# Will this change to a Trainium2 kernel pass its check?

The kernel runs 3 model parts in a row (electra, cnx2, lstm) on the 8 cores of one Trainium2 chip. It is written with Tile and Bass and kept as a source tree under src/, which a build step joins into one file. The check builds it, runs it in the instruction-level simulator with the race detector on, and compares the outputs with a reference. The source before the change passes.

## The change

~~~diff
--- a/src/cnx2/output.py
+++ b/src/cnx2/output.py
@@ -1,3 +1,4 @@
+from src.common.clear import clear as clear_slots
 from src.common.matmul import copy
 from src.common.types import BF16, P
 from src.cnx2.config import CT, D, OWN
@@ -7,10 +8,13 @@
         k.nc.tensor.transpose(ps[:OWN, t * P : (t + 1) * P], k.sb("c_yT")[:, t, :], k.sb("ident")[:, :])
     copy(k, k.sb("c_y")[:, 0, :], ps[:OWN, :], act=True)
 def clear(k):
-    k.nc.gpsimd.memset(k.sb("c_y")[:, 1:, :], 0.0)
-def send(k):
+    clear_slots(k, k.sb("c_y")[:, 1:, :])
+def send(k, behind):
     y = k.sb("c_y")
+    k.nc.gpsimd.tensor_copy(k.sb("scrap")[:1, :1], behind[:1, :1])
     with k.exchange.open_rank0(lambda r: y[:] if r is None else y[:, r, :]) as send:
         send(y[:, 0, :])
+def store(k):
+    y = k.sb("c_y")
     k.nc.sync.dma_start(out=k.outs[1][:, :].rearrange("(r p) n -> p r n", p=OWN), in_=y[:])
 
--- /dev/null
+++ b/src/common/clear.py
@@ -0,0 +1,5 @@
+def clear(k, slots):
+    zeros = k.sb("zeros")[: slots.shape[0], :256]
+    flat = slots.rearrange("p r n -> p (r n)").rearrange("p (r n) -> p r n", n=zeros.shape[-1])
+    k.nc.scalar.copy(flat, zeros.unsqueeze(1).to_broadcast(list(flat.shape)))
+
--- a/src/electra/attention.py
+++ b/src/electra/attention.py
@@ -4,6 +4,7 @@
 from src.common.types import BANK_F32, BF16, F32, P
 from src.common.warm import spin
 from src.electra.config import E, FIRST, HALO, HEAD, NT, OWN, T, WIDE
+from src.electra.qkv import values
 HALF = T // 2
 def scores(k, i):
     s = k.ps(2 * (i % 2), [P, 2, BANK_F32], F32, "s")
@@ -36,14 +37,15 @@
 def attend(k):
     scores(k, 0)
     scores(k, 1)
+    values(k)
     normalize(k, 0)
     for i in range(NT):
-        turn(k, i)
         if i + 2 < NT:
             scores(k, i + 2)
+        turn(k, i)
         if i + 1 < NT:
             normalize(k, i + 1)
-        spin(k, 6 + (i + 1) % 2, 2)
+        spin(k, 6 + (i + 1) % 2, 1)
         mix(k, i)
     windows(k)
 
--- a/src/electra/output.py
+++ b/src/electra/output.py
@@ -1,3 +1,4 @@
+from src.common.clear import clear as clear_slots
 from src.common.matmul import copy
 from src.common.types import BF16, P
 from src.electra.config import D, FIRST, HALO, HEAD, KT, NR, OWN
@@ -7,13 +8,14 @@
         k.nc.tensor.transpose(ps[:NR, c * P : (c + 1) * P], k.sb("e_yT")[:, c, :], k.sb("ident")[:, :])
     copy(k, k.sb("e_y")[:NR, 0, :], ps[:NR, :], act=True)
 def clear(k):
-    k.nc.gpsimd.memset(k.sb("e_y")[:, 1:, :], 0.0)
+    clear_slots(k, k.sb("e_y")[:, 1:, :])
 def send(k, behind):
     y, n = k.sb("e_y"), HEAD + HALO + OWN
     k.nc.gpsimd.tensor_copy(k.sb("scrap")[:1, :1], behind[:1, :1])
     with k.exchange.open_rank0(lambda r: y[:n] if r is None else y[:n, r, :]) as send:
         send(y[:n, 0, :])
-    out = k.outs[0]
+def store(k):
+    y, n, out = k.sb("e_y"), HEAD + HALO + OWN, k.outs[0]
     k.nc.sync.dma_start(out=out[:FIRST, :].rearrange("(r p) n -> p r n", p=HEAD), in_=y[:HEAD])
     k.nc.sync.dma_start(out=out[FIRST:, :].rearrange("(r p) n -> p r n", p=OWN), in_=y[HEAD + HALO : n])
 
--- a/src/electra/plan.py
+++ b/src/electra/plan.py
@@ -7,10 +7,10 @@
 PIECES = 4
 SPANS = [
     *[Span(f"e_x{t}", (P, D), BF16, "begin", "e_qkv") for t in range(NT)],
-    Span("e_xT", (P, KT, T), BF16, "e_qkv", "e_qkv"),
+    Span("e_xT", (P, KT, T), BF16, "e_qkv", "e_attn"),
     Span("e_wqk", (P, KT, 2 * E), BF16, "begin", "e_qkv"),
-    Span("e_wv", (P, KT, E), BF16, "begin", "e_qkv"),
-    Span("e_brow", (1, 3 * E), BF16, "begin", "e_qkv"),
+    Span("e_wv", (P, KT, E), BF16, "begin", "e_attn"),
+    Span("e_brow", (1, 3 * E), BF16, "begin", "e_attn"),
     Span("e_qT", (E, T), BF16, "e_qkv", "e_attn"),
     Span("e_kT", (E, T), BF16, "e_qkv", "e_attn"),
     Span("e_v", (P, NT, E), BF16, "e_qkv", "e_attn"),
--- a/src/electra/qkv.py
+++ b/src/electra/qkv.py
@@ -20,7 +20,7 @@
         nc.vector.tensor_single_scalar(k.sb("e_qT")[:, c], qk[:E, h, :HALF], SCALE, ALU.mult)
         nc.scalar.activation(k.sb("e_kT")[:, c], qk[E:, h, :HALF], ACT.Copy)
 def values(k):
-    xT, row, ones, v = k.sb("e_xT"), k.sb("e_brow"), k.sb("ones"), k.ps(6, [P, NT, E], F32, "v")
+    xT, row, ones, v = k.sb("e_xT"), k.sb("e_brow"), k.sb("ones"), k.ps(7, [P, NT, E], F32, "v")
     for t in range(NT):
         r = slice(t * P, (t + 1) * P)
         pairs = [(xT[:, c, r], k.sb("e_wv")[:, c, :]) for c in range(KT)] + [(ones[:1, :P], row[:, 2 * E :])]
--- a/src/lstm/cell.py
+++ b/src/lstm/cell.py
@@ -12,7 +12,7 @@
     return hb
 def turn(k, step, hb):
     i = step % 2
-    ps, hs = k.ps(2 + i, [P, P], BF16, "hT"), k.sb(f"l_hs{i}")
+    ps, hs = k.ps(2, [P, P], BF16, "hT"), k.sb(f"l_hs{i}")
     k.nc.tensor.transpose(ps[:CU, :], hb[:, :], k.sb("ident")[:, :])
     k.nc.vector.tensor_copy(hs[:], ps[:CU, :])
     return hs
--- a/src/lstm/gates.py
+++ b/src/lstm/gates.py
@@ -1,27 +1,24 @@
 from src.common.types import F32, P
 from src.lstm.config import B, CH, CT, CU, GATES, KR, KT
 class Gates:
-    def __init__(self, k, step):
-        self.k, self.step = k, step
+    def __init__(self, k, step, x):
+        self.k, self.step, self.first = k, step, True
         self.ps = k.ps(step % 2, [P, GATES, CU], F32, "gates")
-        x, rows = k.sb("l_xT"), slice(step * B, (step + 1) * B)
         self.todo = [(k.sb("ones")[:1, :B], k.sb("l_bin"))]
-        self.todo += [(x[:, t % CT, rows], k.sb(f"l_win{t}")) for t in range(KT)]
-        self.first = True
+        self.todo += [(x(t % CT), k.sb(f"l_win{t}")) for t in range(KT)]
     def issue(self, x, w, stop=False):
         for j in range(CH):
             rhs = w[:, :, j::CH]
             out = self.ps[B * j : B * (j + 1), :, :]
             self.k.nc.tensor.matmul(out, x, rhs, start=self.first, stop=stop, tile_position=(0, B * j))
         self.first = False
-    def inputs(self, count=None):
+    def inputs(self, count=None, stop=False):
         count = len(self.todo) if count is None else count
-        for x, w in self.todo[:count]:
-            self.issue(x, w)
+        for i, (x, w) in enumerate(self.todo[:count]):
+            self.issue(x, w, stop=stop and i == count - 1)
         del self.todo[:count]
-    def state(self):
-        assert not self.todo
+    def state(self, stop=True):
         h = self.k.sb("l_h")
         for r in range(KR):
-            self.issue(h[:, self.step, r, :], self.k.sb(f"l_wback{r}"), stop=r == KR - 1)
+            self.issue(h[:, self.step, r, :], self.k.sb(f"l_wback{r}"), stop=stop and r == KR - 1)
 
--- a/src/lstm/mlp.py
+++ b/src/lstm/mlp.py
@@ -2,15 +2,15 @@
 from src.common.types import ACT, F32, P
 from src.lstm.config import FM, H, HT, Q, ROWS
 from src.lstm.plan import COLS, of, stream
-def up(k, c):
+def up(k, c, tiles=range(FM)):
     n, hid = of(k, c, "nTa"), of(k, c, "hid")
-    ps = k.ps(6, [P, FM, ROWS], F32, "mup")
-    for m in range(FM):
-        group(k, ps[:, m, :], [(k.sb(f"l_wmup{t // 3}")[:, t % 3, m * P : (m + 1) * P], n[:, :, t, :]) for t in range(HT)])
-        k.nc.scalar.activation(hid[:, m, :], ps[:, m, :], ACT.Relu, bias=COLS.col(k, "b_mup", m))
-def partial(k, c):
+    for m in tiles:
+        ps = k.ps(6 + m % 2, [P, ROWS], F32, "mup")
+        group(k, ps[:], [(k.sb(f"l_wmup{t // 3}")[:, t % 3, m * P : (m + 1) * P], n[:, :, t, :]) for t in range(HT)])
+        k.nc.scalar.activation(hid[:, m, :], ps[:], ACT.Relu, bias=COLS.col(k, "b_mup", m))
+def partial(k, c, parts=range(H // 512)):
     hid, ys = of(k, c, "hid"), of(k, c, "ys")
-    for n in range(H // 512):
+    for n in parts:
         cols = slice(n * 512, (n + 1) * 512)
         ps = k.ps((7, 4, 5)[n], [P, 512], F32, "mdown")
         group(k, ps[:], [(hid[:, m, :], k.sb(f"l_wmdown{m}")[:, cols]) for m in range(FM)])
--- a/src/lstm/norm.py
+++ b/src/lstm/norm.py
@@ -6,10 +6,13 @@
     zr, n, mv = of(k, c, "zr"), of(k, c, "n"), of(k, c, "mv")
     norms.finish(k, zr[:, :, ZP:], Q, EPS, mv)
     norms.apply(k, n[:].rearrange("p (r n) -> p r n", n=HS), zr[:, :, :ZP].bitcast(BF16), Q, mv)
+def turned(k, c):
+    norms.turned(k, (5, 6), of(k, c, "n"), HT - 2, Q, COLS.cols(k, "g_m"), COLS.cols(k, "b_m"), of(k, c, "nT"))
+def gather(k, c, port):
+    port.gather(of(k, c, "nT")[:], "R p t c -> S p R t c")
 def turn(k, c, port):
-    nT = of(k, c, "nT")
-    norms.turned(k, (5, 6), of(k, c, "n"), HT - 2, Q, COLS.cols(k, "g_m"), COLS.cols(k, "b_m"), nT)
-    port.gather(nT[:], "R p t c -> S p R t c")
+    turned(k, c)
+    gather(k, c, port)
 def open_turn(k, c):
     return k.exchange.open(of(k, c, "nTa")[:], stream=stream(c))
 
--- a/src/lstm/output.py
+++ b/src/lstm/output.py
@@ -1,6 +1,7 @@
+from src.common.clear import clear as clear_slots
 from src.common.matmul import copy, group
 from src.common.types import BF16, F32, P
-from src.lstm.config import HS, NN, NW, Q, ROWS, ZP
+from src.lstm.config import HS, NN, NW, PARTS, Q, ROWS, ZP
 from src.lstm.plan import of
 def open_rows(k, c):
     zr, banks = of(k, c, "zr"), []
@@ -21,14 +22,12 @@
 def rows(k, c):
     close_rows(k, c, open_rows(k, c))
 def clear(k):
-    k.nc.gpsimd.memset(k.sb("l_y")[:], 0.0)
-def open_send(k, c):
+    clear_slots(k, k.sb("l_y")[:])
+def open_send(k):
     y = k.sb("l_y")
-    return k.exchange.open_rank0(lambda r: y[:, c, :] if r is None else y[r * Q : (r + 1) * Q, c, :], stream=f"out{c % 2}")
-def store(k, c):
-    k.nc.sync.dma_start(out=k.outs[2][c * ROWS : (c + 1) * ROWS, :], in_=k.sb("l_y")[:, c, :])
-def send(k, c):
-    with open_send(k, c) as send:
-        send(k.sb("l_y")[:Q, c, :])
-    store(k, c)
+    return k.exchange.open_rank0(lambda r: y[:] if r is None else y[r * Q : (r + 1) * Q])
+def store(k):
+    for c in range(PARTS):
+        engine = k.nc.scalar if c == 1 else k.nc.sync
+        engine.dma_start(out=k.outs[2][c * ROWS : (c + 1) * ROWS, :], in_=k.sb("l_y")[:, c, :])
 
--- a/src/lstm/plan.py
+++ b/src/lstm/plan.py
@@ -33,7 +33,7 @@
     Span("l_iota", (P, CT, HS), F32, "c0_up", "c1_up"),
     Span("l_sel", (P, CT, HS), BF16, "c1_up", "l_out"),
     Span("l_c", (P, CU), F32, "l_begin", "l_recur"),
-    Span("l_xg", (P, CORES, CT, POS), BF16, "c1_down", "l_begin"),
+    Span("l_xg", (P, CORES, CT, POS), BF16, "c1_down", "l_recur"),
     Span("l_xT", (P, CT, T), BF16, "l_begin", "l_out"),
     Span("l_h", (P, STEPS + 1, KR, B), BF16, "c1_sum", "l_out"),
     *[Span(f"l_s{i}", (P, GATES, CU), F32, "l_begin", "l_recur") for i in range(2)],
@@ -69,16 +69,16 @@
         k.stream.load(wback, [(wback[:], w[:, r, :, bass.ds(k.pid * HS, HS)])], gate=gate)
 def load_small(k, gate):
     i, ld, mine = k.ins, k.stream.load, bass.ds(k.pid * HS, HS)
-    b, h0, c0, off, row = (k.sb("l_" + x) for x in ("bin", "h0", "c0", "off", "brow"))
-    ld(off, [(off[:], offsets(k)[bass.ds(k.pid, 1), :].partition_broadcast(P))], gate=gate)
+    b, h0, c0, row = (k.sb("l_" + x) for x in ("bin", "h0", "c0", "brow"))
     ld(b, [(b[:], i["lstm_b_in"][:].rearrange("(o g n) -> o g n", o=1, g=GATES)[:, :, mine])], gate=gate)
     ld(h0, [(h0[:], i["lstm_h0"][:, :])], gate=gate)
     ld(c0, [(c0[B * j : B * (j + 1), :], i["lstm_c0"][:, mine]) for j in range(4)], gate=gate)
     vec = lambda name: i[name][:].rearrange("(o n) -> o n", o=1)
     ld(row, [(row[:, :HS], vec("lstm_b_o")), (row[:, HS:], vec("lstm_b_mdown"))], gate=gate)
     COLS.load(k, {c: i[f"lstm_{c}"][:].rearrange("(t p) -> t p", p=P) for c in COLS.sizes}, gate=gate)
-def offsets(k):
-    return k.nc.inline_tensor(np.array([[HS * (r % 4)] for r in range(CORES)], np.float32), "l_offs")
+def load_offset(k, gate):
+    table, off = k.nc.inline_tensor(np.array([[HS * (r % 4)] for r in range(CORES)], np.float32), "l_offs"), k.sb("l_off")
+    k.stream.load(off, [(off[:], table[bass.ds(k.pid, 1), :].partition_broadcast(P))], gate=gate)
 def load_proj(k, gate):
     wo = k.sb("l_wo")
     k.stream.load(wo, [(wo[:], k.ins["lstm_w_o"][:, :].rearrange("(p r) n -> p r n", p=P))], gate=gate)
--- a/src/lstm/proj.py
+++ b/src/lstm/proj.py
@@ -4,7 +4,7 @@
 class Sums:
     def __init__(self, k, c):
         self.k, self.c = k, c
-        self.ps = k.ps(4, [P, HS], F32, "z")
+        self.ps = k.ps(3, [P, HS], F32, "z")
     def term(self, lhsT, rhs, start=False, stop=False):
         for t in range(PART):
             out = self.ps[B * t : B * (t + 1), :]
@@ -24,9 +24,11 @@
     k.nc.scalar.copy(z[:, :ZP].bitcast(BF16), ps[:])
     with k.exchange.open(of(k, c, "zr")[:], stream=stream(c)) as port:
         port.scatter(z[:], "R (S q) n -> S q R n", q=Q)
-def project(k, c):
+def open_part(k, c):
     sums = Sums(k, c)
     sums.inputs()
+    return sums
+def close_part(k, c, sums):
     sums.states()
     send(k, c, sums.ps)
 
--- a/src/lstm/recur.py
+++ b/src/lstm/recur.py
@@ -1,19 +1,24 @@
 from src.lstm.cell import turn, update
-from src.lstm.config import CH, CU, STEPS
+from src.lstm.config import B, CH, CU, STEPS
 from src.lstm.gates import Gates
 AHEAD = 9
-def run(k, load, between):
-    h = k.sb("l_h")
-    now = Gates(k, 0)
-    now.inputs()
+def first_gates(k):
+    got = k.sb("l_xg")
+    gates = Gates(k, 0, lambda t: got[:, 0, t, :B])
+    gates.state(stop=False)
+    return gates
+def run(k, now, load, between):
+    h, x = k.sb("l_h"), k.sb("l_xT")
     for step in range(STEPS):
         slot = h[:, step + 1].rearrange("p (a j) b -> p a (j b)", j=CH)
         with k.exchange.open(slot, stream="state") as port:
-            now.state()
+            now.state() if step else now.inputs(stop=True)
             load(step)
             hb = update(k, step, now.ps)
-            now = Gates(k, step + 1) if step + 1 < STEPS else None
-            if now:
+            now = None
+            if step + 1 < STEPS:
+                rows = slice((step + 1) * B, (step + 2) * B)
+                now = Gates(k, step + 1, lambda t, rows=rows: x[:, t, rows])
                 now.inputs(AHEAD)
             hs = turn(k, step, hb)
             port.gather(hs[:], "R (p a) c -> S (R p) a c", a=CU // 16)
--- a/src/lstm/tail.py
+++ b/src/lstm/tail.py
@@ -1,56 +1,71 @@
-from src.cnx2 import output as c_output
 from src.common.warm import spin
 from src.lstm import mlp, norm, output, plan, proj
 from src.lstm.config import Q
-def turn(k, c):
-    with norm.open_turn(k, c) as port:
-        norm.turn(k, c, port)
-def down(k, c):
-    with mlp.open_down(k, c) as port:
-        mlp.down(k, c, port)
-AFTER = {
-    4: [(proj.project, 0)],
-    5: [(norm.normalize, 0)],
-    6: [(turn, 0)],
-    7: [(mlp.up, 0)],
-    8: [(down, 0), (proj.project, 1)],
-    9: [(norm.normalize, 1)],
-    10: [(output.rows, 0), (turn, 1), (output.send, 0)],
-}
-LOADS = {i: (plan.load_up, i) for i in range(4)} | {4 + m: (plan.load_down, m) for m in range(3)}
-def load(k, step):
-    if step in LOADS:
-        f, i = LOADS[step]
-        f(k, k.stream.gate(), i)
-def between(k, step):
-    if step == 1:
-        c_output.send(k)
-    for stage, c in AFTER.get(step, ()):
-        stage(k, c)
-def rest(k):
-    sums = proj.Sums(k, 2)
-    sums.inputs()
-    mlp.up(k, 1)
-    sums.states()
-    proj.send(k, 2, sums.ps)
-    with norm.open_turn(k, 2) as port:
-        mlp.partial(k, 1)
-        spin(k, 4, 4)
-        norm.normalize(k, 2)
-        norm.turn(k, 2, port)
-    with mlp.open_down(k, 1) as port:
-        mlp.scatter(k, 1, port)
-    with mlp.open_down(k, 2) as port:
-        spin(k, 4, 6)
-        mlp.up(k, 2)
-        mlp.down(k, 2, port)
-    output.rows(k, 1)
-    banks = output.open_rows(k, 2)
-    with output.open_send(k, 1) as send:
-        send(k.sb("l_y")[: Q, 1, :])
-    output.store(k, 1)
-    with output.open_send(k, 2) as send:
-        output.close_rows(k, 2, banks)
-        send(k.sb("l_y")[: Q, 2, :])
-    output.store(k, 2)
+class Tail:
+    def __init__(self, k):
+        self.k, self.sums = k, {}
+    def open_proj(self, c):
+        self.sums[c] = proj.open_part(self.k, c)
+    def close_proj(self, c):
+        proj.close_part(self.k, c, self.sums.pop(c))
+    def turn(self, c):
+        with norm.open_turn(self.k, c) as port:
+            norm.turn(self.k, c, port)
+    def between(self, step):
+        k = self.k
+        if step == 3:
+            self.open_proj(0)
+        elif step == 4:
+            self.close_proj(0)
+        elif step == 5:
+            norm.normalize(k, 0)
+        elif step == 6:
+            self.turn(0)
+        elif step == 7:
+            mlp.up(k, 0, (0, 1))
+        elif step == 8:
+            mlp.up(k, 0, (2,))
+            self.open_proj(1)
+        elif step == 9:
+            self.close_proj(1)
+            mlp.partial(k, 0, (0,))
+        elif step == 10:
+            norm.normalize(k, 1)
+            mlp.partial(k, 0, (1, 2))
+            with mlp.open_down(k, 0) as port:
+                mlp.scatter(k, 0, port)
+        elif step == 11:
+            self.open_proj(2)
+            norm.turned(k, 1)
+    def load(self, step):
+        k = self.k
+        if step < 4:
+            plan.load_up(k, k.stream.gate(), step)
+        elif step < 7:
+            plan.load_down(k, k.stream.gate(), step - 4)
+    def rest(self):
+        k, y = self.k, self.k.sb("l_y")
+        with norm.open_turn(k, 1) as port:
+            norm.gather(k, 1, port)
+        output.rows(k, 0)
+        self.close_proj(2)
+        with norm.open_turn(k, 2) as port:
+            mlp.up(k, 1)
+            norm.normalize(k, 2)
+            mlp.partial(k, 1, (0,))
+            norm.turn(k, 2, port)
+        mlp.partial(k, 1, (1, 2))
+        with mlp.open_down(k, 1) as port:
+            mlp.scatter(k, 1, port)
+        with mlp.open_down(k, 2) as port:
+            mlp.up(k, 2)
+            mlp.partial(k, 2)
+            mlp.scatter(k, 2, port)
+        output.rows(k, 1)
+        banks = output.open_rows(k, 2)
+        with output.open_send(k) as send:
+            spin(k, 2, 4)
+            output.close_rows(k, 2, banks)
+            send(y[:Q, :, :])
+        output.store(k)
 
--- a/src/schedule.py
+++ b/src/schedule.py
@@ -4,7 +4,8 @@
 from src.common.types import ACT, ALL
 from src.common.warm import spin
 from src.electra import attention, ffn, output as e_output, plan as e_plan, proj, qkv
-from src.lstm import begin, output as l_output, plan as l_plan, recur, tail
+from src.lstm import begin, output as l_output, plan as l_plan, recur
+from src.lstm.tail import Tail
 def specs():
     return {**e_plan.specs(ALL), **c_plan.specs(ALL), **l_plan.specs(ALL)}
 def spans():
@@ -20,14 +21,11 @@
     attention.prepare(k)
     e_plan.load_residual(k)
     e_output.clear(k)
-    c_output.clear(k)
-    l_output.clear(k)
     spin(k, 7, 7)
     k.stage("e_qkv")
     qkv.transpose_x(k)
     spin(k, 7, 3)
     qkv.project(k)
-    qkv.values(k)
     k.stage("e_attn")
     with k.exchange.open(k.sb("e_mixT")[:]) as port:
         attention.attend(k)
@@ -49,13 +47,16 @@
 LOADS = {
     "begin": (
         lambda k, g: l_plan.load_input(k, g, range(5)),
-        lambda k, g: l_plan.load_state(k, g, range(5, 12)),
+        lambda k, g: l_plan.load_offset(k, g),
     ),
     "up": (
         lambda k, g: l_plan.load_input(k, g, range(5, 12)),
+        lambda k, g: l_plan.load_state(k, g, range(4, 12)),
+    ),
+    "down": (
+        lambda k, g: l_plan.load_state(k, g, range(4)),
         lambda k, g: [l_plan.load_small(k, g), l_plan.load_proj(k, g)],
     ),
-    "down": (lambda k, g: l_plan.load_state(k, g, range(5)), lambda k, g: None),
 }
 def block(k, b):
     ex, loads = k.exchange.open, {name: lambda g, f=f: f[b](k, g) for name, f in LOADS.items()}
@@ -71,12 +72,15 @@
         conv.residual(k)
         taps.bias(k, 1)
         taps.build(k, 1, range(4))
+    c_output.clear(k) if b == 0 else l_output.clear(k)
     spin(k, 7, 18)
     with ex(k.sb(f"c{b}_sums")[:]) as port:
         k.stage(f"c{b}_up")
         up.run(k, b, loads["up"])
         if b == 0:
             begin.count(k)
+        else:
+            e_output.store(k)
         grn.run(k, b, port)
     if b:
         begin.select(k)
@@ -106,15 +110,19 @@
     begin.double_gate(k, ["l_bin", *[f"l_wback{r}" for r in range(12)]])
     begin.first_state(k)
     l_plan.COLS.build(k, 7)
-    spin(k, 6, 8)
+    k.stage("l_recur")
+    gates = recur.first_gates(k)
+    spin(k, 6, 5)
     begin.take_input(k)
-    k.stage("l_recur")
-    recur.run(k, lambda step: tail.load(k, step), lambda step: tail.between(k, step))
+    c_output.send(k, k.sb("l_xg")[:, 0, 0, :])
+    c_output.store(k)
+    tail = Tail(k)
+    recur.run(k, gates, tail.load, tail.between)
     k.stage("l_out")
-    tail.rest(k)
+    tail.rest()
 def run(k):
     e = mybir.EngineType
-    with k.tc.manual_schedule(engines={e.PE, e.Activation, e.DVE, e.Pool}):
+    with k.tc.manual_schedule(engines={e.PE, e.Activation, e.DVE, e.Pool, e.SP}):
         electra(k)
         cnx2(k)
         lstm(k)
~~~

## Review

The diff changes the PSUM banks, the SBUF spans and the exchange order of the LSTM tail, and adds two store calls and changes one spin count in src/schedule.py. In which order do the stages, loads and clears stand there before the change, and which helper modules carry them?

~~~text
$ cat -n src/schedule.py | sed -n '1,80p'
1	from concourse import mybir
2	from src.cnx2 import conv, down, grn, output as c_output, plan as c_plan, taps, total, up
3	from src.common import consts
4	from src.common.types import ACT, ALL
5	from src.common.warm import spin
6	from src.electra import attention, ffn, output as e_output, plan as e_plan, proj, qkv
7	from src.lstm import begin, output as l_output, plan as l_plan, recur, tail
8	def specs():
9	    return {**e_plan.specs(ALL), **c_plan.specs(ALL), **l_plan.specs(ALL)}
10	def spans():
11	    return [*consts.SPANS, *e_plan.SPANS, *c_plan.SPANS, *l_plan.SPANS]
12	def electra(k):
13	    e_plan.load_first(k)
14	    consts.build(k)
15	    begin.pick(k)
16	    e_plan.load_rest(k)
17	    for b in range(2):
18	        c_plan.load_params(k, b)
19	    c_plan.load_mask(k)
20	    attention.prepare(k)
21	    e_plan.load_residual(k)
22	    e_output.clear(k)
23	    c_output.clear(k)
24	    l_output.clear(k)
25	    spin(k, 7, 7)
26	    k.stage("e_qkv")
27	    qkv.transpose_x(k)
28	    spin(k, 7, 3)
29	    qkv.project(k)
30	    qkv.values(k)
31	    k.stage("e_attn")
32	    with k.exchange.open(k.sb("e_mixT")[:]) as port:
33	        attention.attend(k)
34	        port.scatter(k.sb("e_mix")[:], "R (p a) S c -> S (R p) a c", a=4)
35	    k.nc.scalar.preload_act_table(ACT.Gelu_apprx_tanh)
36	    k.stage("e_proj")
37	    e_plan.COLS.build(k, 6)
38	    ps = proj.open_sums(k)
39	    c_plan.COLS[0].build(k, 7)
40	    spin(k, 5, 12)
41	    proj.project(k, ps)
42	    k.stage("e_ffn")
43	    y = ffn.ffn(k, {0: lambda g: c_plan.load_weights(k, 0, g), 8: lambda g: c_plan.load_weights(k, 1, g)})
44	    taps.build(k, 0)
45	    taps.bias(k, 0)
46	    k.stage("e_out")
47	    ffn.finish(k, y)
48	    conv.take(k)
49	LOADS = {
50	    "begin": (
51	        lambda k, g: l_plan.load_input(k, g, range(5)),
52	        lambda k, g: l_plan.load_state(k, g, range(5, 12)),
53	    ),
54	    "up": (
55	        lambda k, g: l_plan.load_input(k, g, range(5, 12)),
56	        lambda k, g: [l_plan.load_small(k, g), l_plan.load_proj(k, g)],
57	    ),
58	    "down": (lambda k, g: l_plan.load_state(k, g, range(5)), lambda k, g: None),
59	}
60	def block(k, b):
61	    ex, loads = k.exchange.open, {name: lambda g, f=f: f[b](k, g) for name, f in LOADS.items()}
62	    with ex(k.sb(f"c{b}_hTa")[:]) as port:
63	        k.stage(f"c{b}_conv")
64	        loads["begin"](k.stream.gate())
65	        if b == 0:
66	            down.prepare(k)
67	        conv.run(k, b, port)
68	    if b == 0:
69	        c_plan.COLS[1].build(k, 6)
70	        e_output.rows(k)
71	        conv.residual(k)
72	        taps.bias(k, 1)
73	        taps.build(k, 1, range(4))
74	    spin(k, 7, 18)
75	    with ex(k.sb(f"c{b}_sums")[:]) as port:
76	        k.stage(f"c{b}_up")
77	        up.run(k, b, loads["up"])
78	        if b == 0:
79	            begin.count(k)
80	        grn.run(k, b, port)
~~~

Lines 26 to 80 of src/schedule.py gave part of the old stage order, with the three clears at lines 22 to 24 and the helper modules in lines 2 to 7. The diff moves k.ps in src/lstm/proj.py to bank 3. Which lines in src/ take PSUM banks, and where is ps itself defined?

~~~text
$ grep -rnE '\bps\(|def (ps|sb|stage|open|open_rank0|gate)\b|\"zeros\"|scrap' src
src/electra/proj.py:9:        self.k, self.ps = k, [k.ps(b, [P, HALF], F32, name) for b in banks]
src/electra/output.py:5:    ps = k.ps(6, [P, D], BF16, "y0")
src/electra/output.py:13:    k.nc.gpsimd.tensor_copy(k.sb("scrap")[:1, :1], behind[:1, :1])
src/electra/attention.py:9:    s = k.ps(2 * (i % 2), [P, 2, BANK_F32], F32, "s")
src/electra/attention.py:18:    t = k.ps(4 + i % 2, [P, NT, P], BF16, "pT")
src/electra/attention.py:23:    o, pT = k.ps(6 + i % 2, [E, P], F32, "o"), k.sb(f"e_pT{i % 2}")
src/electra/ffn.py:10:    h = k.ps(2 + m % 4, [P, NR], F32, "h")
src/electra/qkv.py:9:        ps, x = k.ps(t % 4, [P, KT, P], F32, "xT"), k.sb(f"e_x{t}")
src/electra/qkv.py:14:    qk = k.ps(4, [P, 2, BANK_F32], F32, "qk")
src/electra/qkv.py:23:    xT, row, ones, v = k.sb("e_xT"), k.sb("e_brow"), k.sb("ones"), k.ps(6, [P, NT, E], F32, "v")
src/cnx2/down.py:9:        ps = k.ps(t, [P, T], F32, "down")
src/cnx2/grn.py:8:    ps = k.ps(6, [P, 1], F32, "size")
src/cnx2/grn.py:18:    tot = k.ps(7, [P, CORES], F32, "sizes")
src/cnx2/output.py:5:    ps = k.ps(7, [P, D], BF16, "y1")
src/cnx2/total.py:6:    ps = k.ps(6, [P, CT, cols], F32, "total")
src/cnx2/conv.py:25:    diag, banks = k.sb(f"c{b}_diag"), [k.ps(h, [P, HALF], F32, "conv") for h in range(2)]
src/cnx2/up.py:8:        ps = k.ps(3 + m, [P, T], F32, "up")
src/common/params.py:20:        ps = k.ps(bank, [P, self.rows], BF16, f"{self.name}_t")
src/common/transpose.py:3:    ps, ident = k.ps(bank, [P, len(which), rows], BF16, name), k.sb("ident")
src/common/warm.py:3:    z, ps = k.sb("zeros"), k.ps(bank, [P, BANK_F32], F32, "spin")
src/common/arena.py:44:    def stage(self, name):
src/common/stream.py:7:    def gate(self):
src/common/consts.py:6:    Span("zeros", (P, 512), BF16, "begin", LAST),
src/common/consts.py:12:    Span("scrap", (1, 1), BF16, "begin", LAST),
src/common/consts.py:16:    v.memset(k.sb("zeros")[:], 0.0)
src/common/exchange.py:20:    def open(self, dst, stream=None):
src/common/exchange.py:24:    def open_rank0(self, dst, stream="out"):
src/common/kernel.py:16:    def stage(self, name):
src/common/kernel.py:18:    def sb(self, name):
src/common/kernel.py:20:    def ps(self, first, shape, dtype, name):
src/lstm/gates.py:6:        self.ps = k.ps(step % 2, [P, GATES, CU], F32, "gates")
src/lstm/proj.py:7:        self.ps = k.ps(4, [P, HS], F32, "z")
src/lstm/output.py:8:        ps = k.ps((4, 5, 6, 7)[n], [P, NW], F32, "last")
src/lstm/mlp.py:7:    ps = k.ps(6, [P, FM, ROWS], F32, "mup")
src/lstm/mlp.py:15:        ps = k.ps((7, 4, 5)[n], [P, 512], F32, "mdown")
src/lstm/cell.py:15:    ps, hs = k.ps(2 + i, [P, P], BF16, "hT"), k.sb(f"l_hs{i}")
src/lstm/begin.py:16:    ps = k.ps(6, [P, KR, B], BF16, "h0T")
~~~

The grep gave the complete list of k.ps calls in src/: src/lstm/proj.py:7 takes bank 4 before the change, src/lstm/output.py:8 picks banks 4 to 7 by index, and ps is defined at src/common/kernel.py:20. Which rows and which banks does src/lstm/output.py:8 hold open, and which bytes of l_y does each copy write?

~~~text
$ cat -n src/lstm/output.py | sed -n '1,34p'
1	from src.common.matmul import copy, group
2	from src.common.types import BF16, F32, P
3	from src.lstm.config import HS, NN, NW, Q, ROWS, ZP
4	from src.lstm.plan import of
5	def open_rows(k, c):
6	    zr, banks = of(k, c, "zr"), []
7	    for n in range(NN):
8	        ps = k.ps((4, 5, 6, 7)[n], [P, NW], F32, "last")
9	        bias = k.sb("l_brow")[:, HS + n * NW : HS + (n + 1) * NW]
10	        group(k, ps[:Q, :], [(k.sb("ones")[:1, :Q], bias)], stop=False)
11	        z = zr[:, 2 * n : 2 * n + 2, :ZP].bitcast(BF16)
12	        group(k, ps[:Q, :].rearrange("p (r n) -> p r n", n=HS), [(k.sb("ident")[:Q, :Q], z)], start=False, stop=False)
13	        banks.append(ps)
14	    return banks
15	def close_rows(k, c, banks):
16	    y, out = of(k, c, "yr"), k.sb("l_y")
17	    for n, ps in enumerate(banks):
18	        cols = slice(n * NW, (n + 1) * NW)
19	        group(k, ps[:Q, :], [(k.sb("l_pick")[:], y[:, cols])], start=False)
20	        copy(k, out[:Q, c, cols], ps[:Q, :], act=n % 2)
21	def rows(k, c):
22	    close_rows(k, c, open_rows(k, c))
23	def clear(k):
24	    k.nc.gpsimd.memset(k.sb("l_y")[:], 0.0)
25	def open_send(k, c):
26	    y = k.sb("l_y")
27	    return k.exchange.open_rank0(lambda r: y[:, c, :] if r is None else y[r * Q : (r + 1) * Q, c, :], stream=f"out{c % 2}")
28	def store(k, c):
29	    k.nc.sync.dma_start(out=k.outs[2][c * ROWS : (c + 1) * ROWS, :], in_=k.sb("l_y")[:, c, :])
30	def send(k, c):
31	    with open_send(k, c) as send:
32	        send(k.sb("l_y")[:Q, c, :])
33	    store(k, c)
~~~

The diff also moves proj.Sums to bank 3 and splits project in two. Which tiles do the inputs and states methods of src/lstm/proj.py read, and how do the start and stop flags bracket the sum that now stays open from step 3 to step 4?

~~~text
$ cat -n src/lstm/proj.py | sed -n '1,40p'
1	from src.common.types import BF16, F32, P
2	from src.lstm.config import B, CT, HS, KR, PART, Q, ZP
3	from src.lstm.plan import of, stream
4	class Sums:
5	    def __init__(self, k, c):
6	        self.k, self.c = k, c
7	        self.ps = k.ps(4, [P, HS], F32, "z")
8	    def term(self, lhsT, rhs, start=False, stop=False):
9	        for t in range(PART):
10	            out = self.ps[B * t : B * (t + 1), :]
11	            self.k.nc.tensor.matmul(out, lhsT(self.c * PART + t), rhs, start=start, stop=stop, tile_position=(0, B * t))
12	    def inputs(self):
13	        k, x = self.k, self.k.sb("l_xT")
14	        self.term(lambda t: k.sb("ones")[:1, :B], k.sb("l_brow")[:, :HS], start=True)
15	        for i in range(CT):
16	            self.term(lambda t: x[:, i, t * B : (t + 1) * B], k.sb("l_sel")[:, i, :])
17	    def states(self):
18	        h, w = self.k.sb("l_h"), self.k.sb("l_wo")
19	        for r in range(KR):
20	            self.term(lambda t: h[:, t + 1, r, :], w[:, r, :], stop=r == KR - 1)
21	def send(k, c, ps):
22	    z = of(k, c, "z")
23	    k.nc.vector.bn_stats(z[:, ZP:], ps[:])
24	    k.nc.scalar.copy(z[:, :ZP].bitcast(BF16), ps[:])
25	    with k.exchange.open(of(k, c, "zr")[:], stream=stream(c)) as port:
26	        port.scatter(z[:], "R (S q) n -> S q R n", q=Q)
27	def project(k, c):
28	    sums = Sums(k, c)
29	    sums.inputs()
30	    sums.states()
31	    send(k, c, sums.ps)
~~~

The two files showed the sum reading l_xT, l_sel, l_brow, l_h and l_wo with one start and one stop, and output rows holding banks from 4 upward; close_rows writes rows below Q of l_y. The diff shifts spans of e_xT and l_xg, and the first grep named src/common/arena.py:44. How does the arena place tiles and banks?

~~~text
$ cat -n src/common/arena.py | sed -n '1,80p'
1	from dataclasses import dataclass
2	import concourse.bass as bass
3	from src.common.stages import ORDER, STAGES
4	from src.common.types import BANK, size_of
5	ALIGN = 64
6	LIMIT = 207 * 1024
7	@dataclass(frozen=True)
8	class Span:
9	    name: str
10	    shape: tuple
11	    dtype: object
12	    born: str
13	    dies: str
14	    @property
15	    def bytes(self):
16	        n = size_of(self.dtype)
17	        for d in self.shape[1:]:
18	            n *= d
19	        return -(-n // ALIGN) * ALIGN
20	    def meets(self, other):
21	        return ORDER[self.born] <= ORDER[other.dies] and ORDER[other.born] <= ORDER[self.dies]
22	def place(spans):
23	    placed, at = [], {}
24	    for s in sorted(spans, key=lambda s: (-s.bytes, ORDER[s.born], s.name)):
25	        assert s.name not in at, s.name
26	        taken = sorted((at[t.name], at[t.name] + t.bytes) for t in placed if s.meets(t))
27	        off = 0
28	        for lo, hi in taken:
29	            if off + s.bytes <= lo:
30	                break
31	            off = max(off, hi)
32	        at[s.name] = off
33	        placed.append(s)
34	    return at
35	class Arena:
36	    def __init__(self, tc, stack, spans):
37	        self.spans = {s.name: s for s in spans}
38	        self.at = place(spans)
39	        self.top = max(self.at[s.name] + s.bytes for s in spans)
40	        assert self.top <= LIMIT, f"the plan needs {self.top} bytes of {LIMIT}"
41	        self.sbuf = stack.enter_context(tc.tile_pool(name="arena", bufs=1))
42	        self.psum = stack.enter_context(tc.tile_pool(name="banks", bufs=1, space=bass.MemoryType.PSUM))
43	        self.tiles, self.count, self.now = {}, 0, 0
44	    def stage(self, name):
45	        assert ORDER[name] >= self.now, name
46	        self.now = ORDER[name]
47	    def __call__(self, name):
48	        s = self.spans[name]
49	        assert ORDER[s.born] <= self.now <= ORDER[s.dies], f"{name} is not in use in stage {STAGES[self.now]}"
50	        if name not in self.tiles:
51	            self.tiles[name] = self.sbuf.tile(list(s.shape), s.dtype, name=name, offset=self.at[name])
52	        return self.tiles[name]
53	    def bank(self, first, shape, dtype, name):
54	        self.count += 1
55	        return self.psum.tile(list(shape), dtype, name=f"{name}_{self.count}", offset=first * BANK)
~~~

The diff changes when exchanges open and which destination the rank 0 send gives, and the grep placed open and open_rank0 at src/common/exchange.py:20 and :24. Which semaphores, streams and waits guard a send there?

~~~text
$ cat -n src/common/exchange.py | sed -n '1,80p'
1	from contextlib import contextmanager
2	from concourse import mybir
3	from concourse.replica_groups import get_cc_xor_peer_info
4	from src.common.types import CORES, GROUP
5	ARMS = 256
6	class Port:
7	    def __init__(self, c, dst):
8	        self.c, self.dst = c, dst
9	    def gather(self, src, pattern, **sizes):
10	        self._send(src, repeat=pattern, sizes=sizes or None)
11	    def scatter(self, src, pattern, **sizes):
12	        self._send(src, rearrange=pattern, sizes=sizes or None)
13	    def _send(self, src, **word):
14	        inc = self.c.remote_dma_broadcast_einops(self.dst, src, remote_sem=self.c.sems[0], **word)
15	        self.c.wait_inc(self.c.sems[0], inc, acquire=[self.dst])
16	class Exchange:
17	    def __init__(self, k):
18	        self.k = k
19	    @contextmanager
20	    def open(self, dst, stream=None):
21	        with self.k.tc.collective(replica_groups=GROUP, shared_outs=[dst], sems=1, stream=stream) as c:
22	            yield Port(c, dst)
23	    @contextmanager
24	    def open_rank0(self, dst, stream="out"):
25	        whole, tc = dst(None), self.k.tc
26	        with tc.collective(replica_groups=GROUP, shared_outs=[whole], sems=1, stream=stream) as c:
27	            def send(src):
28	                for arm in tc.SwitchCoreId([mybir.EngineType.Pool], n=ARMS):
29	                    rank = arm.logical % CORES
30	                    if rank:
31	                        to = peer(arm, rank)
32	                        c.remote_dma(
33	                            dst(rank), src, remote_sem=c.sems[0],
34	                            pid=to.peer_pid, routing_id=to.peer_routing_id, dma_engine_mask=to.peer_dma_mask,
35	                        )
36	                    else:
37	                        c.wait_entry_barrier(synchronizes=[whole])
38	                        queues = sum(peer(arm, r, sender=r).peer_dma_mask.bit_count() for r in range(1, CORES))
39	                        c.wait_inc(c.sems[0], queues, acquire=[whole])
40	            yield send
41	def peer(arm, xor, sender=0):
42	    return get_cc_xor_peer_info(arm.logical ^ sender, xor, node_id_4=arm.node_id_4)
~~~

The diff widens l_xg to l_recur and moves the load of l_off into a function of its own in src/lstm/plan.py. Which spans, sizes and lifetimes do the LSTM tiles have, and which tiles alternate by part c?

~~~text
$ cat -n src/lstm/plan.py | sed -n '1,80p'
1	import concourse.bass as bass
2	import numpy as np
3	from src.common.arena import Span
4	from src.common.params import Columns
5	from src.common.types import BF16, CORES, F32, P
6	from src.lstm.config import B, CT, CU, FM, FS, GATES, H, HS, HT, IN, KR, KT, PARTS, POS, Q, ROWS, STEPS, T, ZW
7	COLS = Columns("l", dict(b_mup=FM, g_m=HT, b_m=HT), "c0_conv", "l_begin", "l_out")
8	SETS = 2
9	def part_spans(c):
10	    l = f"l{c}_"
11	    return [
12	        Span(l + "z", (ROWS, ZW), F32, "l_recur", "l_out"),
13	        Span(l + "zr", (Q, CORES, ZW), F32, "l_recur", "l_out"),
14	        Span(l + "mv", (Q, 4), F32, "l_recur", "l_out"),
15	        Span(l + "n", (Q, H), BF16, "l_recur", "l_out"),
16	        Span(l + "nT", (P, HT, Q), BF16, "l_recur", "l_out"),
17	        Span(l + "nTa", (P, CORES, HT, Q), BF16, "l_recur", "l_out"),
18	        Span(l + "hid", (P, FM, ROWS), BF16, "l_recur", "l_out"),
19	        Span(l + "ys", (ROWS, H), BF16, "l_recur", "l_out"),
20	        Span(l + "yr", (ROWS, H), BF16, "l_recur", "l_out"),
21	    ]
22	def stream(c):
23	    return f"rows{c % SETS}"
24	def of(k, c, name):
25	    return k.sb(f"l{c % SETS}_{name}")
26	SPANS = [
27	    *[Span(f"l_win{t}", (P, GATES, HS), BF16, "c0_conv", "l_recur") for t in range(KT)],
28	    *[Span(f"l_wback{r}", (P, GATES, HS), BF16, "c0_down", "l_recur") for r in range(KR)],
29	    Span("l_bin", (1, GATES, HS), BF16, "c0_conv", "l_recur"),
30	    Span("l_h0", (B, H), BF16, "c0_conv", "l_begin"),
31	    Span("l_c0", (P, HS), BF16, "c0_conv", "l_begin"),
32	    Span("l_off", (P, 1), F32, "c0_conv", "c1_up"),
33	    Span("l_iota", (P, CT, HS), F32, "c0_up", "c1_up"),
34	    Span("l_sel", (P, CT, HS), BF16, "c1_up", "l_out"),
35	    Span("l_c", (P, CU), F32, "l_begin", "l_recur"),
36	    Span("l_xg", (P, CORES, CT, POS), BF16, "c1_down", "l_begin"),
37	    Span("l_xT", (P, CT, T), BF16, "l_begin", "l_out"),
38	    Span("l_h", (P, STEPS + 1, KR, B), BF16, "c1_sum", "l_out"),
39	    *[Span(f"l_s{i}", (P, GATES, CU), F32, "l_begin", "l_recur") for i in range(2)],
40	    *[Span(f"l_t{i}", (P, 3, CU), F32, "l_begin", "l_recur") for i in range(2)],
41	    *[Span(f"l_hb{i}", (P, CU), BF16, "l_begin", "l_recur") for i in range(2)],
42	    *[Span(f"l_hs{i}", (CU, P), BF16, "l_begin", "l_recur") for i in range(2)],
43	    Span("l_wo", (P, KR, HS), BF16, "c0_conv", "l_out"),
44	    Span("l_brow", (1, HS + H), BF16, "c0_conv", "l_out"),
45	    *[Span(f"l_wmup{t}", (P, 3, FS), BF16, "l_recur", "l_out") for t in range(HT // 3)],
46	    *[Span(f"l_wmdown{m}", (P, H), BF16, "l_recur", "l_out") for m in range(FM)],
47	    Span("l_pick", (ROWS, Q), BF16, "begin", "l_out"),
48	    Span("l_y", (ROWS, PARTS, H), BF16, "begin", "l_out"),
49	    *COLS.spans,
50	    *[s for c in range(SETS) for s in part_spans(c)],
51	]
52	def specs(all8):
53	    return {
54	        "lstm_w_o": (None, all8),
55	        "lstm_b_o": (all8,),
56	        "lstm_w_mup": (None, all8),
57	        "lstm_b_mup": (all8,),
58	        "lstm_w_mdown": (all8, None),
59	    }
60	def load_input(k, gate, tiles):
61	    w = k.ins["lstm_w_in"][:, :].rearrange("(t p) (g n) -> p t g n", p=P, g=GATES)
62	    for t in tiles:
63	        win = k.sb(f"l_win{t}")
64	        k.stream.load(win, [(win[:], w[:, t, :, bass.ds(k.pid * HS, HS)])], gate=gate)
65	def load_state(k, gate, tiles):
66	    w = k.ins["lstm_w_back"][:, :].rearrange("(p r) (g n) -> p r g n", p=P, g=GATES)
67	    for r in tiles:
68	        wback = k.sb(f"l_wback{r}")
69	        k.stream.load(wback, [(wback[:], w[:, r, :, bass.ds(k.pid * HS, HS)])], gate=gate)
70	def load_small(k, gate):
71	    i, ld, mine = k.ins, k.stream.load, bass.ds(k.pid * HS, HS)
72	    b, h0, c0, off, row = (k.sb("l_" + x) for x in ("bin", "h0", "c0", "off", "brow"))
73	    ld(off, [(off[:], offsets(k)[bass.ds(k.pid, 1), :].partition_broadcast(P))], gate=gate)
74	    ld(b, [(b[:], i["lstm_b_in"][:].rearrange("(o g n) -> o g n", o=1, g=GATES)[:, :, mine])], gate=gate)
75	    ld(h0, [(h0[:], i["lstm_h0"][:, :])], gate=gate)
76	    ld(c0, [(c0[B * j : B * (j + 1), :], i["lstm_c0"][:, mine]) for j in range(4)], gate=gate)
77	    vec = lambda name: i[name][:].rearrange("(o n) -> o n", o=1)
78	    ld(row, [(row[:, :HS], vec("lstm_b_o")), (row[:, HS:], vec("lstm_b_mdown"))], gate=gate)
79	    COLS.load(k, {c: i[f"lstm_{c}"][:].rearrange("(t p) -> t p", p=P) for c in COLS.sizes}, gate=gate)
80	def offsets(k):
~~~

The arena refuses over 207 KiB, places every span anew and puts each bank tile at its bank offset; open_rank0 waits for the entry barrier on the whole destination, on Pool, in the rank 0 arm. l_xg is (P, CORES, CT, POS). From src/schedule.py, begin.take_input follows: how does src/lstm/begin.py fill and read l_xg, l_off, l_sel and slot 0 of l_h?

~~~text
$ cat -n src/lstm/begin.py | sed -n '1,70p'
1	from src.common.types import ALU, AXIS, BF16, CORES, P
2	from src.lstm.config import B, CH, CT, HS, KR, POS, Q, ROWS
3	G = 2
4	def take_input(k):
5	    got, x = k.sb("l_xg"), k.sb("l_xT")
6	    x = x[:].rearrange("p t (r c) -> p r t c", c=POS)
7	    k.nc.vector.tensor_copy(x[:, 0], got[:, 0])
8	    for r in range(1, CORES):
9	        k.nc.gpsimd.tensor_copy(x[:, r], got[:, r])
10	def double_gate(k, names):
11	    for name in names:
12	        g = k.sb(name)[:, G, :]
13	        k.nc.vector.tensor_scalar_mul(g, g, 2.0)
14	def first_state(k):
15	    h0, ident = k.sb("l_h0"), k.sb("ident")
16	    ps = k.ps(6, [P, KR, B], BF16, "h0T")
17	    for r in range(KR):
18	        k.nc.tensor.transpose(ps[:, r, :], h0[:, r::KR], ident[:B, :B])
19	    k.nc.vector.tensor_copy(k.sb("l_h")[:, 0], ps[:])
20	    c0, c = k.sb("l_c0"), k.sb("l_c")
21	    for j in range(CH):
22	        s = slice(B * j, B * (j + 1))
23	        k.nc.vector.tensor_single_scalar(c[s, :], c0[s, j::CH], 0.5, ALU.mult)
24	def pick(k):
25	    rows = k.sb("ident")[:ROWS, :ROWS].rearrange("p (r q) -> p q r", q=Q)
26	    with k.nc.allow_low_precision("a sum of zeros and one 1"):
27	        k.nc.vector.tensor_reduce(k.sb("l_pick")[:], rows, AXIS.X, ALU.add)
28	def count(k):
29	    k.nc.gpsimd.iota(k.sb("l_iota")[:], [[P, CT], [-1, HS]], base=0, channel_multiplier=1, allow_small_or_imprecise_dtypes=True)
30	def select(k):
31	    k.nc.vector.tensor_single_scalar(k.sb("l_sel")[:], k.sb("l_iota")[:], k.sb("l_off")[:, 0:1], ALU.is_equal)
~~~

In src/electra/attention.py the diff moves scores(i + 2) ahead of turn(i) and calls values there, whose bank goes from 6 to 7 in src/electra/qkv.py. Which PSUM and SBUF tiles do scores, normalize, turn and mix read and write?

~~~text
$ cat -n src/electra/attention.py | sed -n '1,55p'
1	import concourse.bass as bass
2	from src.common import softmax
3	from src.common.matmul import copy, group
4	from src.common.types import BANK_F32, BF16, F32, P
5	from src.common.warm import spin
6	from src.electra.config import E, FIRST, HALO, HEAD, NT, OWN, T, WIDE
7	HALF = T // 2
8	def scores(k, i):
9	    s = k.ps(2 * (i % 2), [P, 2, BANK_F32], F32, "s")
10	    q = k.sb("e_qT")[:, i * P : (i + 1) * P]
11	    for h in range(2):
12	        group(k, s[:, h, :HALF], [(q, k.sb("e_kT")[:, h * HALF : (h + 1) * HALF])])
13	    softmax.exponentials(k, s[:, :, :HALF], k.sb(f"e_p{i}")[:, :], k.sb("e_soft")[:, i, :])
14	def normalize(k, i):
15	    softmax.normalize(k, k.sb(f"e_p{i}")[:, :], k.sb("e_soft")[:, i, :])
16	def turn(k, i):
17	    p, pT = k.sb(f"e_p{i}"), k.sb(f"e_pT{i % 2}")
18	    t = k.ps(4 + i % 2, [P, NT, P], BF16, "pT")
19	    for c in range(NT):
20	        k.nc.tensor.transpose(t[:, c, :], p[:, c * P : (c + 1) * P], k.sb("ident")[:, :])
21	    copy(k, pT[:], t[:], act=i % 2 == 0)
22	def mix(k, i):
23	    o, pT = k.ps(6 + i % 2, [E, P], F32, "o"), k.sb(f"e_pT{i % 2}")
24	    group(k, o[:], [(k.sb("e_v")[:, c, :], pT[:, c, :]) for c in range(NT)])
25	    k.nc.scalar.copy(k.sb("e_oT")[:, i * P : (i + 1) * P], o[:])
26	    if i == 1:
27	        heads = k.sb("e_oT")[:, :FIRST].rearrange("e (s c) -> e s c", c=HEAD)
28	        k.nc.gpsimd.tensor_copy(k.sb("e_mix")[:, :, :HEAD], heads)
29	def windows(k):
30	    m, o = k.sb("e_mix"), k.sb("e_oT")
31	    wide = o[:, FIRST - HALO : T - HALO].rearrange("e (s c) -> e s c", c=OWN)
32	    wide = bass.AP(wide.tensor, wide.offset, [*wide.ap[:-1], (1, WIDE)])
33	    k.nc.vector.tensor_copy(m[:, :, HEAD:], wide)
34	def prepare(k):
35	    k.nc.gpsimd.memset(k.sb("e_oT")[:, T:], 0.0)
36	def attend(k):
37	    scores(k, 0)
38	    scores(k, 1)
39	    normalize(k, 0)
40	    for i in range(NT):
41	        turn(k, i)
42	        if i + 2 < NT:
43	            scores(k, i + 2)
44	        if i + 1 < NT:
45	            normalize(k, i + 1)
46	        spin(k, 6 + (i + 1) % 2, 2)
47	        mix(k, i)
48	    windows(k)
~~~

The arena places all spans anew, so the longer spans in the diff need sizes. Which numbers do the config lines give, and which Span lines stand in the plans?

~~~text
$ grep -rnE '^[A-Z][A-Z0-9_, ]* = .*[0-9A-Z]$|^    \*?\[?Span\(f?"[ec]|^STAGES|^ORDER' src
src/electra/proj.py:6:HALF = D // 2
src/electra/config.py:2:T = 640
src/electra/config.py:3:NT = T // P
src/electra/config.py:4:D = 512
src/electra/config.py:5:KT = D // P
src/electra/config.py:6:E = D // CORES
src/electra/config.py:7:FF = 2048
src/electra/config.py:8:FT = FF // P
src/electra/config.py:9:EPS = 1e-5
src/electra/config.py:10:SCALE = 0.125
src/electra/config.py:11:FIRST = 256
src/electra/config.py:12:HEAD = FIRST // CORES
src/electra/config.py:13:OWN = (T - FIRST) // CORES
src/electra/config.py:14:HALO = 3
src/electra/config.py:15:WIDE = OWN + 2 * HALO
src/electra/config.py:16:NR = HEAD + WIDE
src/electra/plan.py:7:PIECES = 4
src/electra/plan.py:9:    *[Span(f"e_x{t}", (P, D), BF16, "begin", "e_qkv") for t in range(NT)],
src/electra/plan.py:10:    Span("e_xT", (P, KT, T), BF16, "e_qkv", "e_qkv"),
src/electra/plan.py:11:    Span("e_wqk", (P, KT, 2 * E), BF16, "begin", "e_qkv"),
src/electra/plan.py:12:    Span("e_wv", (P, KT, E), BF16, "begin", "e_qkv"),
src/electra/plan.py:13:    Span("e_brow", (1, 3 * E), BF16, "begin", "e_qkv"),
src/electra/plan.py:14:    Span("e_qT", (E, T), BF16, "e_qkv", "e_attn"),
src/electra/plan.py:15:    Span("e_kT", (E, T), BF16, "e_qkv", "e_attn"),
src/electra/plan.py:16:    Span("e_v", (P, NT, E), BF16, "e_qkv", "e_attn"),
src/electra/plan.py:17:    *[Span(f"e_p{i}", (P, T), BF16, "e_attn", "e_attn") for i in range(NT)],
src/electra/plan.py:18:    *[Span(f"e_pT{i}", (P, NT, P), BF16, "e_attn", "e_attn") for i in range(2)],
src/electra/plan.py:19:    Span("e_soft", (P, NT, 4), F32, "e_attn", "e_attn"),
src/electra/plan.py:20:    Span("e_oT", (E, T + HALO), BF16, "begin", "e_attn"),
src/electra/plan.py:21:    Span("e_mix", (E, CORES, NR), BF16, "e_attn", "e_proj"),
src/electra/plan.py:22:    Span("e_mixT", (P, KT, NR), BF16, "e_attn", "e_proj"),
src/electra/plan.py:23:    Span("e_res", (NR, D), BF16, "begin", "e_proj"),
src/electra/plan.py:24:    Span("e_wo", (P, KT, D), BF16, "begin", "e_proj"),
src/electra/plan.py:25:    Span("e_orow", (1, 2 * D), BF16, "begin", "e_ffn"),
src/electra/plan.py:26:    Span("e_n", (NR, D), BF16, "e_proj", "e_out"),
src/electra/plan.py:27:    Span("e_x1T", (P, KT, NR), BF16, "e_proj", "e_ffn"),
src/electra/plan.py:28:    *[Span(f"e_wup{q}", (P, KT, FF // PIECES), BF16, "begin", "e_ffn") for q in range(PIECES)],
src/electra/plan.py:29:    *[Span(f"e_wdown{q}", (P, FT // PIECES, D), BF16, "begin", "e_ffn") for q in range(PIECES)],
src/electra/plan.py:30:    Span("e_hid", (P, FT, NR), BF16, "e_ffn", "e_ffn"),
src/electra/plan.py:31:    Span("e_st", (P, 2, 6), F32, "e_proj", "e_out"),
(104 lines in all)
~~~

Those lines showed l_xg filling l_xT from core 0 first, scores(i + 2) and turn(i) using separate e_p tiles, and bank 7 taken by spin at even i and by mix at odd i; sizes for the LSTM tiles were not shown. The arena refuses use outside a span. Where in src/ do e_y and c_y live and get sent, and is to_broadcast used already?

~~~text
$ grep -rnE '"[ec]_y"|output\.(rows|send)|unsqueeze|to_broadcast|^(B|T|POS|STEPS|Q|ROWS|PART|PARTS|NN|NW|HS|CT|CU|CH|KR|KT|IN|H|CORES|P|LAST|STAGES) = |"c0_conv", "c0|stage\(f?"|take_output|l_xg|dma_start' src
src/electra/config.py:2:T = 640
src/electra/config.py:5:KT = D // P
src/electra/output.py:8:    copy(k, k.sb("e_y")[:NR, 0, :], ps[:NR, :], act=True)
src/electra/output.py:10:    k.nc.gpsimd.memset(k.sb("e_y")[:, 1:, :], 0.0)
src/electra/output.py:12:    y, n = k.sb("e_y"), HEAD + HALO + OWN
src/electra/output.py:17:    k.nc.sync.dma_start(out=out[:FIRST, :].rearrange("(r p) n -> p r n", p=HEAD), in_=y[:HEAD])
src/electra/output.py:18:    k.nc.sync.dma_start(out=out[FIRST:, :].rearrange("(r p) n -> p r n", p=OWN), in_=y[HEAD + HALO : n])
src/electra/plan.py:34:    Span("e_y", (NR, CORES, D), BF16, "begin", "c1_up"),
src/electra/plan.py:71:    pool.dma_start(out=res[:HEAD, :], in_=x[bass.ds(pid * HEAD, HEAD), :])
src/electra/plan.py:72:    pool.dma_start(out=res[HEAD:hi, :], in_=x[bass.ds(pid * OWN + (FIRST - HALO), OWN + HALO), :])
src/electra/plan.py:73:    pool.dma_start(out=res[hi:, :], in_=x[bass.ds(after, HALO), :])
src/cnx2/config.py:2:T = 384
src/cnx2/config.py:4:CT = D // P
src/cnx2/output.py:8:    copy(k, k.sb("c_y")[:, 0, :], ps[:OWN, :], act=True)
src/cnx2/output.py:10:    k.nc.gpsimd.memset(k.sb("c_y")[:, 1:, :], 0.0)
src/cnx2/output.py:12:    y = k.sb("c_y")
src/cnx2/output.py:15:    k.nc.sync.dma_start(out=k.outs[1][:, :].rearrange("(r p) n -> p r n", p=OWN), in_=y[:])
src/cnx2/total.py:14:    k.nc.gpsimd.tensor_add(res1[:], res1[:], k.sb("c1_bl")[:].unsqueeze(2).to_broadcast([P, CT, OWN]))
src/cnx2/plan.py:38:    Span("c_y", (OWN, CORES, D), BF16, "begin", "l_recur"),
src/cnx2/conv.py:13:        k.nc.vector.tensor_mul(edge, edge, mask[:, at : at + HALO].unsqueeze(1).to_broadcast([P, KT, HALO]))
src/cnx2/conv.py:16:    bl = k.sb("c0_bl")[:].unsqueeze(2)
src/cnx2/conv.py:17:    g.tensor_add(res[:, :KT, :], y[:, :, HEAD:], bl[:, :KT].to_broadcast([P, KT, WIDE]))
src/cnx2/conv.py:18:    g.tensor_add(res[:, KT:, :], y[:, : CT - KT, HEAD:], bl[:, KT:].to_broadcast([P, CT - KT, WIDE]))
src/cnx2/conv.py:21:        g.tensor_mul(edge, edge, k.sb("c_mask")[:, at : at + HALO].unsqueeze(1).to_broadcast([P, CT, HALO]))
src/cnx2/taps.py:6:    ident = k.sb("ident")[:].rearrange("p (o q) -> p o q", o=1).to_broadcast([P, TAPS, P])
src/cnx2/taps.py:8:        k.nc.vector.tensor_tensor(diag[:, t], ident, taps[:, t, :].unsqueeze(2).to_broadcast([P, TAPS, P]), ALU.mult)
src/schedule.py:26:    k.stage("e_qkv")
src/schedule.py:31:    k.stage("e_attn")
src/schedule.py:36:    k.stage("e_proj")
src/schedule.py:42:    k.stage("e_ffn")
src/schedule.py:46:    k.stage("e_out")
src/schedule.py:63:        k.stage(f"c{b}_conv")
src/schedule.py:70:        e_output.rows(k)
src/schedule.py:76:        k.stage(f"c{b}_up")
src/schedule.py:85:        k.stage(f"c{b}_down")
src/schedule.py:95:    k.stage("c0_sum")
src/schedule.py:96:    e_output.send(k, k.sb("c0_yr")[:, 0, :])
src/schedule.py:99:    with k.exchange.open(k.sb("l_xg")[:]) as port:
src/schedule.py:100:        k.stage("c1_sum")
src/schedule.py:104:    k.stage("l_begin")
(74 lines in all)
~~~

The result showed e_y living to c1_up, c_y to l_recur, e_output.send at src/schedule.py:96 ahead of the new store, and to_broadcast already in use; the LSTM sizes were not shown. The diff sends all parts of l_y in one remote_dma. Which lines in lib/ bound the size or fix the increments of a remote_dma?

~~~text
$ grep -rnE 'def remote_dma\b|remote_dma.*(size|bytes|inc|limit|desc)|assert.*(remote|peer_dma|dma_engine_mask)|dma_engine_mask.*(bit_count|inc)' lib/concourse
(library or docs, not printed)
~~~

The last grep pointed to lib/concourse/tile.py:1108 and lib/concourse/bass_core_rust.pyi:242 for remote_dma, but its lines showed no size bound, so the larger l_y send stays open. The banks, the shared part tiles and the spans of e_y and c_y are followed on printed lines. Does the check of the changed kernel pass?

## Verdict

1. PSUM: src/lstm/proj.py:7 moves the sum from bank 4 to 3, and hT, before in banks 2 and 3 by turns, now takes only 2. The third sum stays open across rows(0), which takes banks 4 to 7 (src/lstm/output.py:8). Gates keep 0 and 1, turned takes 5 and 6, spin before the last close takes 2. None of these takes bank 3.
2. Electra: normalize(i) precedes scores(i + 2); turn(i) reads e_p{i}, not s (src/electra/attention.py:16-21). values uses bank 7, scores 0 to 3.
3. Parts 0 and 2 share tiles (src/lstm/plan.py:24-25). rows(0) reads zr and yr before close_proj(2) scatters into zr. The last open_rows takes zr of part 2. Within each part the order scatter, turn, down is kept.
4. First gates: src/lstm/begin.py:6-7 puts core 0 first in l_xT, so l_xg[:, 0] is the same input, likely with POS at least B. l_xg now lives to l_recur. state starts and inputs stops the group.
5. e_y lives to c1_up, and its send (src/schedule.py:96) precedes the new store; c_y lives to l_recur. The clears precede their sends, whose rank 0 arm waits for the entry barrier (src/common/exchange.py:37).
6. Open: the total against 207 KiB (src/common/arena.py:40), the size rule of the single l_y send, and SP blocked by the stores. The l_y send weighs most; its rank 0 count comes from masks, not bytes (line 38), so it likely passes.

Forecast: passes.

## The check

~~~text
tile_stack_electra_cnx2_lstm.py: 44 modules, 1332 lines
Relative error of output 0 in the simulator: 4.383e-03
Relative error of output 1 in the simulator: 5.747e-03
Relative error of output 2 in the simulator: 6.816e-03
1 passed
~~~

## What the pass rests on

The check passed, so the open points of memory total, send size and SP order did not fail, which does not show how near they were. The sum that stays open past output.rows(0) rests on bank 3. When does Tile release a tile at a fixed offset whose bytes a later tile takes: at its last use, or at the new allocation?

~~~text
$ grep -rnE 'waiting for tile slot|overlapping.*(tile|release)|release.*(last use|overlap|automatic|implicit)|tile.*released' lib/concourse
(library or docs, not printed)
~~~

The grep pointed to lib/concourse/tile_autobufs.py:3791, whose comment speaks of an allocation depending on prior releases, but no line fixed when the release stands. The diff keeps the z bank open across other work. Where does lib/concourse/tile.py mention releases, and is the release after the last access?

~~~text
$ grep -rnE '[Rr]elease' lib/concourse/tile.py
(library or docs, not printed)
~~~

The lines of lib/concourse/tile.py did not show when a bank tile is released, so its timing is likely the last access. The sum opened at step 11 is closed in rest after output.rows(0), which takes bank 4 first. Does the build refuse the kernel when the sum goes back to bank 4?

The choice of bank 3 in src/lstm/proj.py keeps the third sum apart from output.rows(0). The sum is opened at step 11 and closed in rest after rows(0), whose first tile, named last, takes bank 4. With the sum in bank 4, that tile must wait for the release of z, and z is released likely after close_proj(2), whose matmuls stand behind the matmuls of rows(0) on the tensor engine. The allocation and the release should then wait on each other, and Tile's scheduler should find the cycle at the build.

~~~diff
--- a/src/lstm/proj.py
+++ b/src/lstm/proj.py
@@ -4,7 +4,7 @@
 class Sums:
     def __init__(self, k, c):
         self.k, self.c = k, c
-        self.ps = k.ps(3, [P, HS], F32, "z")
+        self.ps = k.ps(4, [P, HS], F32, "z")
     def term(self, lhsT, rhs, start=False, stop=False):
         for t in range(PART):
             out = self.ps[B * t : B * (t + 1), :]
~~~

A deadlock at the build is likely: Tile's scheduler should report that the tile named last in bank 4 waits for the slot held by the third z tile, and the simulator should never run.

~~~text
tile_stack_electra_cnx2_lstm.py: 44 modules, 1332 lines
E   concourse.bass_interp.DeadlockException: Deadlock detected!
E   Tile last_146_3845 (needed by I-3846, InstMatmult from src/common/matmul.py:5) is waiting for a slot of tag 'offset=8192 bytes=2048 bufs=1 align_bytes=32' of pool 'banks' (bufs=1); all of that tag's slots are held by z_143_3792.
E   If the tiles on a line above must be live at the same time, raise bufs= for their tag or give some of them another tag.
E   If tiles on the same bytes must be live at the same time, give one of them other bytes, for example with offset= or a larger ring window.
Core 0 deadlocked waiting for tile slot last_146_3845 (space=PSUM, bytes=262144, tag=Some("offset=8192 bytes=2048 bufs=1 align_bytes=32_banks_98")) in I-3846
(cores stuck: [0]; every core's waits and its program are in check.log)
1 failed
~~~

## Why

The third sum z is opened at step 11 in src/lstm/tail.py and closed in rest after output.rows(0), whose tiles named last take banks 4 to 7. In bank 3 it stays clear of them, and the check passed. With only z put back in bank 4, last_146_3845 waited for the slot at offset 8192, held by z_143_3792, whose closing matmuls are written after those of rows(0): a deadlock at the build. The memory total, the single l_y send and the order of the stores rest on the pass alone. To carry away: in the source before the change and in the version that passed, no other tile took the third z's bank between its first and last matmul; in the failing version output.rows(0) asked for it in between, and the build deadlocked.

Read before the verdict: src/schedule.py:1-80, src/lstm/output.py:1-34, src/lstm/proj.py:1-40, src/common/arena.py:1-80, src/common/exchange.py:1-80, src/lstm/plan.py:1-80, src/lstm/begin.py:1-70, src/electra/attention.py:1-55.
